# Will this change to a Trainium2 kernel pass its check?

The kernel runs 3 model parts in a row (electra, cnx2, lstm) on the 8 cores of one Trainium2 chip. It is written with Tile and Bass and kept as a source tree under src/, which a build step joins into one file. The check builds it, runs it in the instruction-level simulator with the race detector on, and compares the outputs with a reference. The source before the change passes.

## The change

~~~diff
--- a/src/common/weave.py
+++ b/src/common/weave.py
@@ -31,8 +31,8 @@
             while quanta and name in self.stages:
                 self.step(name)
                 quanta -= 1
-    def race(self):
+    def race(self, quanta):
         while self.stages:
             for name in reversed([*self.stages]):
-                self.step(name)
+                self.window(name, quanta)
 
--- a/src/lstm/chain.py
+++ b/src/lstm/chain.py
@@ -31,10 +31,11 @@
                     side.add(names[c], tail.tail(env, c, projection.ps))
         side.share(EMITS, 3 if i < 4 else 1)
         warm(env, 1 if any(n in side.stages for n in names) else 6)
-        side.share(names, 2)
+        for name in names:
+            side.window(name, 2)
     warm(env, 6)
     projection.step(STEPS - 1)
     side.finish(*EMITS)
     side.add(names[-1], tail.tail(env, len(CHUNKS) - 1, projection.ps))
-    side.race()
+    side.race(2)
 
--- a/src/lstm/tail.py
+++ b/src/lstm/tail.py
@@ -2,6 +2,7 @@
 from src.common.norms import inverse_root
 from src.common.transposes import flip
 from src.common.vectors import column
+from src.common.weave import AWAY
 from src.lstm.config import BANKS, CHUNKS, EPS, HT, KT, OWN, SEQ, slot
 from src.lstm.plan import HID
 def tiles(env, i):
@@ -27,7 +28,7 @@
     nc.vector.tensor_tensor(t("z")[:], ps[:], t("res")[:], ALU.add)
     nc.vector.bn_stats(t("stats")[:], t("z")[:])
     env.exchange.gather(t("all_stats")[:], t("stats")[:], "R p c -> S p R c")
-    yield
+    yield AWAY
     small, zn, znT, out = t("small"), t("zn"), t("znT"), t("hin")
     nc.vector.bn_aggr(small[:, 0:2], t("all_stats")[:].rearrange("p r c -> p (r c)"))
     inverse_root(env, small[:, 2:3], small[:, 1:2], EPS)
@@ -38,7 +39,7 @@
     flip(env, znT[0:64, 1:2, :], [t("znb")[:, 128:192]], BANKS["flip"], nc.vector.tensor_copy)
     pairs = [(out[:, 0:8, :], znT[:, 0, :]), (out[:, 8:12, :], znT[0:64, 1, :])]
     env.exchange.send(pairs, out[:], repeat="R (b u) n -> S (R u) b n", sizes={"u": 16})
-    yield
+    yield AWAY
     for m in range(HT):
         ups = env.arena.turn(BANKS["up"], [128, n], name="lup")
         for kt in range(KT):
~~~

## Review

Nothing has been read so far beyond the change itself. This look opens src/common/weave.py whole: what do window, share, step, finish and race do before the change, and what does a yielded AWAY mean to them?

~~~text
$ cat -n src/common/weave.py | sed -n '1,60p'
1	DONE, AWAY = object(), object()
2	def run_all(stage):
3	    for _ in stage:
4	        pass
5	class Side:
6	    def __init__(self):
7	        self.stages = {}
8	    def add(self, name, stage):
9	        assert name not in self.stages, name
10	        self.stages[name] = stage
11	    def step(self, name):
12	        got = next(self.stages[name], DONE)
13	        if got is DONE:
14	            del self.stages[name]
15	        return got
16	    def go(self, name, quanta=1):
17	        for _ in range(quanta):
18	            if name not in self.stages:
19	                return
20	            self.step(name)
21	    def window(self, name, quanta):
22	        for _ in range(quanta):
23	            if name not in self.stages or self.step(name) in (AWAY, DONE):
24	                return
25	    def finish(self, *names):
26	        for name in names:
27	            while name in self.stages:
28	                self.step(name)
29	    def share(self, names, quanta):
30	        for name in names:
31	            while quanta and name in self.stages:
32	                self.step(name)
33	                quanta -= 1
34	    def race(self):
35	        while self.stages:
36	            for name in reversed([*self.stages]):
37	                self.step(name)
~~~

src/common/weave.py lines 21 to 33 show that window stops a stage at AWAY, while share spends its quanta on names in order. This look opens src/lstm/chain.py: how are EMITS, names and the projection steps ordered in each iteration, and when is each tail added?

~~~text
$ cat -n src/lstm/chain.py | sed -n '1,60p'
1	from src.cnx2 import emit
2	from src.common.env import ACT
3	from src.common.warm import warm
4	from src.electra import emit as e_emit
5	from src.electra.config import SECOND
6	from src.lstm import recur, tail
7	from src.lstm.config import CHUNKS, STEPS
8	EMITS = ("cnx2 emit", "electra emit a", "electra emit b")
9	def run(env):
10	    side, projection = env.side, tail.Projection(env)
11	    side.finish("electra b")
12	    env.nc.scalar.preload_act_table(ACT.Sigmoid)
13	    side.finish("lstm prepare")
14	    side.add("cnx2 emit", emit.emit(env))
15	    side.add("electra emit b", e_emit.emit(env, SECOND))
16	    side.add("unpack", emit.unpack(env))
17	    warm(env, 4)
18	    side.go("unpack")
19	    env.stream.advance("l_xin_2")
20	    names = [f"tail {c}" for c in range(len(CHUNKS))]
21	    ps = recur.drive(env, 0)
22	    for i in range(STEPS):
23	        recur.step(env, i, ps)
24	        side.go("unpack", 1)
25	        if i + 1 < STEPS:
26	            ps = recur.drive(env, i + 1)
27	        if i > 0:
28	            projection.step(i - 1)
29	            for c, (first, steps) in enumerate(CHUNKS):
30	                if first + steps == i:
31	                    side.add(names[c], tail.tail(env, c, projection.ps))
32	        side.share(EMITS, 3 if i < 4 else 1)
33	        warm(env, 1 if any(n in side.stages for n in names) else 6)
34	        side.share(names, 2)
35	    warm(env, 6)
36	    projection.step(STEPS - 1)
37	    side.finish(*EMITS)
38	    side.add(names[-1], tail.tail(env, len(CHUNKS) - 1, projection.ps))
39	    side.race()
~~~

src/lstm/chain.py lines 22 to 39 show that share gave up to two steps in total to the tails, first name first; now each tail gets a window of two. This look opens src/lstm/tail.py: which tiles, PSUM banks and exchanges does one tail use, and where are its yields?

~~~text
$ cat -n src/lstm/tail.py | sed -n '1,75p'
1	from src.common.env import ACT, ALU
2	from src.common.norms import inverse_root
3	from src.common.transposes import flip
4	from src.common.vectors import column
5	from src.lstm.config import BANKS, CHUNKS, EPS, HT, KT, OWN, SEQ, slot
6	from src.lstm.plan import HID
7	def tiles(env, i):
8	    return lambda name: env.tile(f"l_{name}_{i}")
9	def bias_row(env, ps, n, bias):
10	    env.nc.tensor.matmul(ps, lhsT=env.tile("ones")[0:1, :n], rhs=bias, start=True, stop=False)
11	class Projection:
12	    def __init__(self, env):
13	        self.env, self.ps = env, None
14	    def step(self, i):
15	        env, nc = self.env, self.env.nc
16	        first, steps = next(c for c in CHUNKS if c[0] <= i < sum(c))
17	        if i == first:
18	            self.ps = env.arena.turn(BANKS["proj"], [steps * SEQ, OWN], name="proj")
19	        out = self.ps[(i - first) * SEQ : (i - first + 1) * SEQ, :]
20	        bias_row(env, out, SEQ, env.tile("l_bo")[:])
21	        for kt in range(KT):
22	            q, b = slot(kt)
23	            nc.tensor.matmul(out, lhsT=env.tile("l_trail")[:, i + 1, q, b, :], rhs=env.tile("l_wo")[:, kt, :], start=False, stop=kt == KT - 1)
24	def tail(env, i, ps):
25	    nc, t, (first, steps) = env.nc, tiles(env, i), CHUNKS[i]
26	    n, rows = steps * SEQ, slice(first * SEQ, (first + steps) * SEQ)
27	    nc.vector.tensor_tensor(t("z")[:], ps[:], t("res")[:], ALU.add)
28	    nc.vector.bn_stats(t("stats")[:], t("z")[:])
29	    env.exchange.gather(t("all_stats")[:], t("stats")[:], "R p c -> S p R c")
30	    yield
31	    small, zn, znT, out = t("small"), t("zn"), t("znT"), t("hin")
32	    nc.vector.bn_aggr(small[:, 0:2], t("all_stats")[:].rearrange("p r c -> p (r c)"))
33	    inverse_root(env, small[:, 2:3], small[:, 1:2], EPS)
34	    nc.vector.tensor_scalar(zn[:], t("z")[:], small[:, 0:1], small[:, 2:3], op0=ALU.subtract, op1=ALU.mult)
35	    nc.vector.tensor_tensor(zn[:], zn[:], env.tile("l_g")[:n, :], ALU.mult)
36	    nc.vector.tensor_tensor(t("znb")[:], zn[:], env.tile("l_b")[:n, :], ALU.add)
37	    flip(env, znT[:, 0:1, :], [t("znb")[:, 0:128]], BANKS["flip"], nc.vector.tensor_copy)
38	    flip(env, znT[0:64, 1:2, :], [t("znb")[:, 128:192]], BANKS["flip"], nc.vector.tensor_copy)
39	    pairs = [(out[:, 0:8, :], znT[:, 0, :]), (out[:, 8:12, :], znT[0:64, 1, :])]
40	    env.exchange.send(pairs, out[:], repeat="R (b u) n -> S (R u) b n", sizes={"u": 16})
41	    yield
42	    for m in range(HT):
43	        ups = env.arena.turn(BANKS["up"], [128, n], name="lup")
44	        for kt in range(KT):
45	            nc.tensor.matmul(ups[:], lhsT=env.tile("l_up")[:, kt, m * 128 : (m + 1) * 128], rhs=out[:, kt, :], start=kt == 0, stop=kt == KT - 1)
46	        nc.scalar.activation(t("hid")[:, m, :], ups[:], ACT.Relu, bias=column(env, "l_hid", HID, "lstm_b_mup")[:, m : m + 1])
47	        if n > 32:
48	            env.exchange.gather(t("hall")[:, :, m, :], t("hid")[:, m, :], "R p n -> S p R n")
49	            yield
50	    if n == 32:
51	        env.exchange.gather(t("hall")[:], t("hid")[:], "R p m n -> S p R m n")
52	        yield
53	    ys = env.arena.turn(BANKS["down"], [n, OWN], name="ldown")
54	    bias_row(env, ys[:], n, env.tile("l_bdown")[:])
55	    for m in range(HT):
56	        for r in range(8):
57	            nc.tensor.matmul(ys[:], lhsT=t("hall")[:, r, m, :], rhs=env.tile("l_down")[:, HT * r + m, :], start=False, stop=(m, r) == (HT - 1, 7))
58	        if m < HT - 1:
59	            yield
60	    nc.vector.tensor_tensor(t("y")[:], ys[:], t("z")[:], ALU.add)
61	    every = env.dram["y2"]
62	    env.exchange.collect(every[rows, :], lambda r: every[rows, r * OWN : (r + 1) * OWN], t("y")[:], env.outs[2][rows, :])
~~~

This look opens src/lstm/config.py: what are CHUNKS, STEPS, BANKS, SEQ, OWN and slot, so that the number of tails alive together can be worked out?

~~~text
$ cat -n src/lstm/config.py | sed -n '1,60p'
1	D, GATES, SEQ, STEPS, OWN = 1536, 4, 32, 12, 192
2	GROUPS, WIDE, SLIM = 4, 48, 16
3	KT = 12
4	XK = 6
5	HIDDEN, MINE = 3072, 384
6	HT = MINE // 128
7	EPS = 1e-5
8	SPLIT = ("core_a", "core_b", "hbm")
9	SHARDS = {
10	    "lstm_h0": (None, SPLIT),
11	    "lstm_c0": (None, SPLIT),
12	    "lstm_w_o": (None, SPLIT),
13	    "lstm_b_o": (SPLIT,),
14	    "lstm_g_m": (SPLIT,),
15	    "lstm_b_m": (SPLIT,),
16	    "lstm_w_mup": (None, SPLIT),
17	    "lstm_b_mup": (SPLIT,),
18	    "lstm_w_mdown": (None, SPLIT),
19	    "lstm_b_mdown": (SPLIT,),
20	}
21	CHUNKS = ((0, 4), (4, 4), (8, 3), (11, 1))
22	BANKS = {"prepare": (5, 6), "gates": (0, 1), "proj": (2, 3), "flip": (4,), "up": (5,), "down": (6,)}
23	def slot(kt):
24	    j, t = divmod(kt, 3)
25	    return (2 * j + t, 0) if t < 2 else (2 * j, 1)
~~~

src/lstm/tail.py lines 53 to 62 hold the ldown tile of bank 6 open across two yields, and src/lstm/config.py gives CHUNKS of 4, 4, 3 and 1 steps. Hazards now: two tails open in bank 6, exchange semaphores out of order. Where is arena.turn defined, and who calls it?

~~~text
$ grep -rnE 'def turn|\.turn\(|def gather|def send|def collect|class Arena|class Exchange' src
src/electra/project.py:15:    ps = env.arena.turn(PROJECT["qk"], [128, part.cols], name="qk")
src/electra/rows.py:31:    ps = env.arena.turn(part.banks["up"], [128, GROUP, n], name="up")
src/electra/attend.py:7:        ps = env.arena.turn(part.banks["scores"], [128, 2, 512], name="scores")
src/electra/attend.py:22:        ps = env.arena.turn(part.banks["keys"], [128, part.cols], name="keys")
src/electra/attend.py:31:        ps = env.arena.turn(part.banks["mix"], [n, 4, 65], name="mix")
src/electra/attend.py:39:def send(env, part):
src/electra/load.py:29:    vectors.turn(env, "e_chan", PROJECT["vectors"])
src/cnx2/mlp.py:15:    ps = [env.arena.turn(BANKS["up"], [128, 8, OWN], name="up") for _ in range(HT)]
src/cnx2/mlp.py:50:        banks = [env.arena.turn(BANKS["down"], [128, n], name="down") for _ in piece]
src/cnx2/conv.py:9:    u = env.arena.turn(BANKS["piece"], [128, len(piece), OWN], name="conv")
src/cnx2/fold.py:8:    ps = env.arena.turn(BANKS["piece"], [128, len(piece), got.shape[3]], name="fold")
src/cnx2/load.py:24:    vectors.turn(env, "c_chan", BANKS["prepare"])
src/cnx2/load.py:26:    vectors.turn(env, "c_hid", BANKS["prepare"])
src/common/arena.py:28:class Arena:
src/common/arena.py:50:    def turn(self, banks, shape, dtype=F32, name="turn"):
src/common/transposes.py:5:    ps = env.arena.turn(banks, [width, len(blocks), n + n % 2], BF16, name="flip")
src/common/vectors.py:17:def turn(env, name, banks):
src/common/vectors.py:32:    ps = env.arena.turn(banks, [128, tiles], name="bias")
src/common/exchange.py:5:class Exchange:
src/common/exchange.py:16:    def send(self, pairs, landing, key=None, **pattern):
src/common/exchange.py:26:    def gather(self, out, in_, pattern, landing=None, **how):
src/common/exchange.py:30:    def collect(self, landing, spot, in_, out):
src/common/norms.py:38:                self.mean = self.env.arena.turn(self.banks, [128, n], name="mean")
src/common/norms.py:47:        v = env.arena.turn(self.banks, [n, 1], name="var")
src/common/norms.py:55:        self.rstd = env.arena.turn(self.banks, [128, n], name="rstd")
src/lstm/recur.py:6:def send(env, i):
src/lstm/recur.py:13:    ps = env.arena.turn(BANKS["gates"], [128, GATES, WIDE], name="gates")
src/lstm/tail.py:18:            self.ps = env.arena.turn(BANKS["proj"], [steps * SEQ, OWN], name="proj")
src/lstm/tail.py:43:        ups = env.arena.turn(BANKS["up"], [128, n], name="lup")
src/lstm/tail.py:53:    ys = env.arena.turn(BANKS["down"], [n, OWN], name="ldown")
src/lstm/load.py:35:    vectors.turn(env, "l_hid", BANKS["prepare"])
~~~

The grep placed turn at src/common/arena.py line 50, with callers in electra, cnx2, common and lstm files, lstm/tail.py lines 18, 43 and 53 among them. This look opens src/common/arena.py: does turn give a bank a new tile at once, and what becomes of the tile that held it?

~~~text
$ cat -n src/common/arena.py | sed -n '1,75p'
1	import concourse.bass as bass
2	from src.common.env import BF16, F32
3	SBUF_BYTES = 207 * 1024
4	BANK_BYTES = 2048
5	BANKS = 8
6	SIZE = {BF16: 2, F32: 4}
7	def width(shape, dtype):
8	    n = SIZE[dtype]
9	    for d in shape[1:]:
10	        n *= d
11	    return -(-n // 32) * 32
12	def lay_out(plan, order):
13	    at = {stage: i for i, stage in enumerate(order)}
14	    placed, offsets = [], {}
15	    for name, (shape, dtype, first, last) in sorted(plan.items(), key=lambda kv: (-width(*kv[1][:2]), kv[0])):
16	        a, b, w = at[first], at[last], width(shape, dtype)
17	        assert a <= b, name
18	        busy = sorted((lo, hi) for lo, hi, c, d in placed if not (d < a or b < c))
19	        spot = 0
20	        for lo, hi in busy:
21	            if spot + w <= lo:
22	                break
23	            spot = max(spot, hi)
24	        offsets[name] = spot
25	        placed.append((spot, spot + w, a, b))
26	        assert spot + w <= SBUF_BYTES, f"{name}: SBUF is full at {spot + w}"
27	    return offsets, max(hi for _, hi, _, _ in placed)
28	class Arena:
29	    def __init__(self, tc, stack, plan, order):
30	        self.plan, self.tiles, self.lasting = plan, {}, {}
31	        self.offsets, self.used = lay_out(plan, order)
32	        self.sbuf = stack.enter_context(tc.tile_pool(name="arena", bufs=1))
33	        self.psum = stack.enter_context(tc.tile_pool(name="banks", bufs=1, space=bass.MemoryType.PSUM))
34	        self.turns = {}
35	    def tile(self, name):
36	        if name not in self.tiles:
37	            shape, dtype, _, _ = self.plan[name]
38	            self.tiles[name] = self.sbuf.tile(list(shape), dtype, name=name, tag=name, offset=self.offsets[name])
39	        return self.tiles[name]
40	    def bank(self, at, shape, dtype=F32, name="bank"):
41	        assert at * BANK_BYTES + width(shape, dtype) <= BANKS * BANK_BYTES
42	        return self.psum.tile(list(shape), dtype, name=f"{name}_{at}", tag=f"{name}_{at}_{self.count()}", offset=at * BANK_BYTES)
43	    def fixed(self, key, at, shape, dtype=F32):
44	        if key not in self.lasting:
45	            self.lasting[key] = self.bank(at, shape, dtype, name=key)
46	        return self.lasting[key]
47	    def count(self):
48	        self.turns["n"] = self.turns.get("n", 0) + 1
49	        return self.turns["n"]
50	    def turn(self, banks, shape, dtype=F32, name="turn"):
51	        k = self.turns[banks] = self.turns.get(banks, -1) + 1
52	        return self.bank(banks[k % len(banks)], shape, dtype, name)
~~~

src/common/arena.py lines 40 to 52 give each turn a fresh tag at the bank's fixed offset, with no release there. This look opens src/common/exchange.py, named by the grep: how do send, gather and collect pick their semaphores, and does the order of tails matter to them?

~~~text
$ cat -n src/common/exchange.py | sed -n '1,60p'
1	from contextlib import ExitStack
2	from concourse import mybir
3	from concourse.replica_groups import get_cc_xor_peer_info
4	from src.common.env import CORES, GROUPS
5	class Exchange:
6	    def __init__(self, env):
7	        self.env, self.stack, self.round, self.taken = env, None, None, 0
8	        self.sent = {}
9	    def open(self, sems, landings, stream=None):
10	        self.stack, self.taken = ExitStack(), 0
11	        self.round = self.stack.enter_context(self.env.tc.collective(replica_groups=GROUPS, shared_outs=landings, sems=sems, stream=stream))
12	    def close(self):
13	        assert self.taken == len(self.round.sems), (self.taken, len(self.round.sems))
14	        self.stack.close()
15	        self.round = None
16	    def send(self, pairs, landing, key=None, **pattern):
17	        sem, total, sent = self.round.sems[self.taken], 0, self.sent.setdefault(key or landing.tensor.name, [])
18	        self.taken += 1
19	        for out, in_ in pairs:
20	            total += self.round.remote_dma_broadcast_einops(out, in_, remote_sem=sem, **pattern)
21	            sent.append(self.round.last_trigger)
22	        self.round.wait_inc(sem, total, acquire=[landing])
23	    def read_early(self, reader, key):
24	        for trigger in self.sent[key]:
25	            self.env.tc.declare_no_dep(reader.ins, trigger.ins, reason="the arrival covers the data of every core")
26	    def gather(self, out, in_, pattern, landing=None, **how):
27	        self.send([(out, in_)], out if landing is None else landing, repeat=pattern, **how)
28	    def scatter(self, out, in_, pattern, landing=None, **how):
29	        self.send([(out, in_)], out if landing is None else landing, rearrange=pattern, **how)
30	    def collect(self, landing, spot, in_, out):
31	        nc, sem = self.env.nc, self.round.sems[self.taken]
32	        self.taken += 1
33	        ways = [[get_cc_xor_peer_info(chip + r, r) for r in range(CORES)] for chip in range(0, 128, CORES)]
34	        counts = {tuple(way.peer_dma_mask.bit_count() for way in chip) for chip in ways}
35	        assert len(counts) == 1, counts
36	        for arm in self.env.tc.SwitchCoreId([mybir.EngineType.Pool, mybir.EngineType.SP], n=128):
37	            rank = arm.logical % CORES
38	            way = ways[arm.logical // CORES][rank]
39	            how = dict(pid=way.peer_pid, routing_id=way.peer_routing_id, dma_engine_mask=way.peer_dma_mask)
40	            self.round.remote_dma(spot(rank), in_, remote_sem=sem, **how)
41	            if rank == 0:
42	                self.round.wait_inc(sem, sum(*counts), acquire=[landing])
43	                nc.sync.dma_start(out=out, in_=landing)
~~~

src/common/exchange.py lines 17 to 18 take semaphores in call order. This look asks, over the whole of src/, where exchange rounds are opened and closed, and where their semaphores are listed or numbered: can two exchanges of one round share a semaphore?

~~~text
$ grep -rnE 'sems|exchange\.(open|close)|semaphore' src
src/schedule.py:44:    env.exchange.open(3 + 2 * (2 * len(PIECES) + 1) + 1, [env.tile(n)[:] for n in names] + [y0[:, :]])
src/schedule.py:50:    env.exchange.open(len(PIECES) + 2 + 1 + STEPS + 1 + sum(4 if steps == 1 else 6 for _, steps in CHUNKS), [env.tile(n)[:] for n in names] + [env.dram["y0"][:, :], y1[:, :], mine[:, :], y2[:, :]], stream="lstm")
src/schedule.py:52:    env.exchange.close()
src/schedule.py:77:        env.exchange.close()
src/common/stream.py:11:        self.rings = [[env.tc.alloc_semaphore(f"stream_{k}_{n}") for n in range(RING)] for k in range(2)]
src/common/exchange.py:9:    def open(self, sems, landings, stream=None):
src/common/exchange.py:11:        self.round = self.stack.enter_context(self.env.tc.collective(replica_groups=GROUPS, shared_outs=landings, sems=sems, stream=stream))
src/common/exchange.py:13:        assert self.taken == len(self.round.sems), (self.taken, len(self.round.sems))
src/common/exchange.py:17:        sem, total, sent = self.round.sems[self.taken], 0, self.sent.setdefault(key or landing.tensor.name, [])
src/common/exchange.py:31:        nc, sem = self.env.nc, self.round.sems[self.taken]
src/common/pipeline.py:4:    def __init__(self, env, semaphores):
src/common/pipeline.py:5:        self.env, self.sems, self.counts = env, semaphores, dict.fromkeys(semaphores, 0)
src/common/pipeline.py:16:        inst.then_inc(self.sems[engine], 1)
src/common/pipeline.py:17:        return self.sems[engine], self.counts[engine]
src/common/pipeline.py:41:        return {(self.sems[e], self.counts[e]): [t[:] for t in tiles.values()] for e, tiles in self.touched.items()}
src/common/pipeline.py:45:        self.sems = {engine: env.tc.alloc_semaphore(f"{name}_{engine}") for engine in ("tensor", "scalar", "vector")}
src/common/pipeline.py:50:            section = Section(self.env, self.sems)
~~~

src/common/exchange.py lines 17, 18 and 31, 32 take a fresh index per exchange and src/schedule.py line 50 sizes the list. This look opens src/schedule.py: which order and stages surround the lstm chain?

~~~text
$ cat -n src/schedule.py | sed -n '1,80p'
1	from src.cnx2 import chain as c_chain
2	from src.cnx2 import load as c_load
3	from src.cnx2 import mlp as c_mlp
4	from src.cnx2.config import PIECES, SHARDS as C_SHARDS
5	from src.cnx2.plan import PLAN as C_PLAN, STAGES as C_STAGES
6	from src.common import consts
7	from src.common.arena import Arena
8	from src.common.env import BF16
9	from src.common.exchange import Exchange
10	from src.common.pipeline import Pipeline
11	from src.common.stream import LIMIT, Stream
12	from src.common.warm import warm
13	from src.common.weave import Side
14	from src.electra import chain as e_chain
15	from src.electra import load as e_load
16	from src.electra import project as e_project
17	from src.electra.config import SHARDS as E_SHARDS
18	from src.electra.plan import PLAN as E_PLAN
19	from src.lstm import chain as l_chain
20	from src.lstm import load as l_load
21	from src.lstm import recur as l_recur
22	from src.lstm.config import CHUNKS, SHARDS as L_SHARDS, STEPS
23	from src.lstm.plan import PLAN as L_PLAN, STAGES as L_STAGES
24	SHARDS = E_SHARDS | C_SHARDS | L_SHARDS
25	ORDER = ["start", "c_load", "e_project", "e_attend_a", "e_rows_a", *C_STAGES, *L_STAGES, "end"]
26	PLAN = consts.PLAN | E_PLAN | C_PLAN | L_PLAN
27	LATE = {"e_attend_b": "c_up_0", "e_rows_b": "c_emit", "e_emit_a": "l_recur", "e_emit_b": "l_recur", "c_emit_": "l_recur"}
28	def settle(plan):
29	    early = {"e_attend_b": "e_rows_a", "e_rows_b": "e_rows_a", "e_emit_a": "c_conv_0", "e_emit_b": "c_conv_0", "c_emit": "c_fold_1"}
30	    return {name: (shape, dtype, early.get(first, first), LATE.get(last, last)) for name, (shape, dtype, first, last) in plan.items()}
31	def plan_loads(env):
32	    ll = l_load.loads(env)
33	    small, now = e_load.loads(env)
34	    env.stream.vectors(small + c_load.vector_loads(env))
35	    env.stream.vectors_later = {"e_got_a": ll["small"]}
36	    env.stream.load(now)
37	    rest = c_load.loads(env, 0) + c_load.loads(env, 1) + ll["in"] + ll["back"] + ll["out"] + ll["up"] + ll["down"]
38	    sizes = {"e_got_a": 3.6, "c_edges": 1.2, "c_hall_0_2": 0.6, "c_sizes_0": 0.5, "c_got_0_2": 1.3, "c_hall_1_2": 0.8, "c_sizes_1": 0.5}
39	    env.stream.plan({key: (mb * 1e6, LIMIT) for key, mb in sizes.items()} | {"l_xin_2": (0, 300_000)}, rest)
40	def open_first_round(env):
41	    y0 = env.dram["y0"] = env.nc.dram_tensor("y0_rows", [640, 512], BF16)
42	    names = ["e_got_a", "c_edges", "e_got_b", "c_sizes_0", "c_sizes_1"]
43	    names += [f"c_{t}_{b}_{p}" for t in ("hall", "got") for b in range(2) for p in range(len(PIECES))]
44	    env.exchange.open(3 + 2 * (2 * len(PIECES) + 1) + 1, [env.tile(n)[:] for n in names] + [y0[:, :]])
45	def open_second_round(env):
46	    y1 = env.dram["y1"] = env.nc.dram_tensor("y1_rows", [384, 768], BF16)
47	    mine = env.dram["y1_mine"] = env.nc.dram_tensor("y1_mine", [384, 192], BF16)
48	    y2 = env.dram["y2"] = env.nc.dram_tensor("y2_rows", [384, 1536], BF16)
49	    names = ["l_xin_0", "l_xin_1", "l_xin_2", "l_trail", *(f"l_{t}_{i}" for i in range(len(CHUNKS)) for t in ("all_stats", "hin", "hall"))]
50	    env.exchange.open(len(PIECES) + 2 + 1 + STEPS + 1 + sum(4 if steps == 1 else 6 for _, steps in CHUNKS), [env.tile(n)[:] for n in names] + [env.dram["y0"][:, :], y1[:, :], mine[:, :], y2[:, :]], stream="lstm")
51	def next_round(env):
52	    env.exchange.close()
53	    open_second_round(env)
54	    l_recur.share_first(env)
55	def run(env, stack):
56	    nc, tc = env.nc, env.tc
57	    env.arena = Arena(tc, stack, settle(PLAN), ORDER)
58	    print("SBUF bytes per partition:", env.arena.used)
59	    env.exchange, env.stream, env.side = Exchange(env), Stream(env), Side()
60	    env.next_round = lambda: next_round(env)
61	    env.pipes = {name: Pipeline(env, name) for name in ("chain", "side")}
62	    with tc.manual_schedule():
63	        e_load.first(env)
64	        consts.make(env)
65	        warm(env, 11)
66	        env.ranks = {"sync": nc.sync.partition_id(), "vector": nc.vector.partition_id(), "gpsimd": nc.gpsimd.partition_id()}
67	        e_project.set_ones(env)
68	        c_load.edges(env)
69	        c_mlp.clear_edges(env)
70	        l_load.clear_pads(env)
71	        open_first_round(env)
72	        plan_loads(env)
73	        e_chain.run(env)
74	        c_chain.run(env)
75	        env.side.add("lstm prepare", l_load.prepare(env))
76	        l_chain.run(env)
77	        env.exchange.close()
~~~

src/schedule.py enters manual_schedule at line 62 and runs the three chains inside it. This look asks which docs pages describe manual_schedule and pool tiles with an offset.

~~~text
$ grep -rnE 'manual_schedule|pool\.tile\(.*offset|released tile|slot_waits|still (in use|live)' docs
(library or docs, not printed)
~~~

The docs grep pointed to programming-models/02-tile.md lines 48 to 56 and 184 to 194. This look reads the first range: what happens to the earlier tile once another takes its bytes?

~~~text
$ cat -n docs/trainium-docs/programming-models/02-tile.md | sed -n '44,72p'
(library or docs, not printed)
~~~

For tiles placed with offset=, 02-tile.md has a first write wait for the last use of earlier tiles on the same bytes. The docs grep pointed to 02-tile.md lines 184 to 194 for the manual schedule. This look asks what a manual schedule does when an instruction waits on one that was written later on the same engine.

~~~text
$ cat -n docs/trainium-docs/programming-models/02-tile.md | sed -n '180,225p'
(library or docs, not printed)
~~~

02-tile.md says that, in a manual schedule, a compile stops as a deadlock where an instruction needs a pool slot and nothing but a later instruction of its own engine frees it (line 206); a waiting instruction also delays those written after it on its engine (line 205). Steps counted from src/lstm/tail.py, weave.py and chain.py put two ldown tiles open in bank 6.

## Verdict

1. The change replaces one shared budget of two tail steps by a two-step window per tail, ended early at the first two yields of tail.py; race now gives up to two steps per turn.
2. Before, tails 0 and 1 ended in the loop at i=7 and i=11; the race alternated single steps, so tail 3 (n=32, six segments) closed ldown in round six just before tail 2 (n=96, eight segments) opened it.
3. Now tail 1 runs segment 1 at i=8, 2 at i=9, 3 and 4 at i=10, 5 and 6 at i=11; tail 2 runs segment 1 at i=11.
4. Race round one: tail 3 segment 1, tail 2 segment 2, tail 1 segments 7 and 8. Round two: tail 3 segment 2, tail 2 segments 3 and 4. Round three: tail 3 segments 3 and 4, opening ldown; tail 2 segments 5 and 6, opening another ldown.
5. BANKS["down"] is (6,), and arena.py places both at the same offset. Tail 2's bias_row must await tail 3's last use, the add into y, which needs tensor matmuls written later. manual_schedule keeps the written order, and a waiting instruction delays those written after it on its engine (02-tile.md line 205), so the wait cannot end.
6. Closed: exchange.py takes a fresh semaphore per exchange, with the number unchanged; gates use banks 0 and 1.
7. Open: the release code itself was not read. The deadlock weighs most.

Forecast: deadlock.

## The check

~~~text
tile_stack_electra_cnx2_lstm.py: 37 modules, 1365 lines
E   concourse.bass_interp.DeadlockException: Deadlock detected!
E   Tile ldown_6_4526 (needed by I-4527, InstMatmult from src/lstm/tail.py:11) is waiting for a slot of tag 'ldown_6_146' of pool 'banks' (bufs=1); live tiles on the bytes of that tag's free slots: ldown_6_4500.
E   If tiles on the same bytes must be live at the same time, give one of them other bytes, for example with offset= or a larger ring window.
Core 0 deadlocked waiting for tile slot ldown_6_4526 (space=PSUM, bytes=262144, tag=Some("ldown_6_146_banks_98")) in I-4527
(cores stuck: [0]; every core's waits and its program are in check.log)
1 failed
~~~

## Finding the cause

The check stopped in Tile's scheduler: ldown_6_4526 waits for ldown_6_4500, first needed at src/lstm/tail.py line 11, as traced. src/lstm/plan.py has not been printed so far; which stages do the last tail tiles there cover?

~~~text
$ cat -n src/lstm/plan.py | sed -n '38,44p'
38	        f"l_znT_{i}": ([128, 2, n], BF16, "l_recur", "l_tail"),
39	        f"l_hin_{i}": ([128, KT, n], BF16, "c_fold_1", "l_tail"),
40	        f"l_hid_{i}": ([128, HT, n], BF16, "l_recur", "l_tail"),
41	        f"l_hall_{i}": ([128, 8, HT, n], BF16, "c_fold_1", "l_tail"),
42	        f"l_y_{i}": ([n, OWN], BF16, "l_recur", "l_tail"),
43	    }
44	STAGES = ["l_recur", "l_tail"]
~~~

The scheduler message names instruction I-4527 for ldown_6_4526; this look asks check.log which instructions stand parked.

~~~text
$ grep -rnE 'ldown|lup_|proj_|gates_|tail.py' check.log
3:Core 0, ins I-4528, InstMatmult from src/lstm/tail.py:58 deadlocked waiting for instruction I-4527, InstMatmult from src/lstm/tail.py:11 to start in instruction I-4528
4:Core 0, ins I-4529, InstMatmult from src/lstm/tail.py:58 deadlocked waiting for instruction I-4528, InstMatmult from src/lstm/tail.py:58 to start in instruction I-4529
5:Core 0, ins I-4530, InstMatmult from src/lstm/tail.py:58 deadlocked waiting for instruction I-4529, InstMatmult from src/lstm/tail.py:58 to start in instruction I-4530
6:Core 0, ins I-4531, InstMatmult from src/lstm/tail.py:58 deadlocked waiting for instruction I-4530, InstMatmult from src/lstm/tail.py:58 to start in instruction I-4531
7:Core 0, ins I-4532, InstMatmult from src/lstm/tail.py:58 deadlocked waiting for instruction I-4531, InstMatmult from src/lstm/tail.py:58 to start in instruction I-4532
8:Core 0, ins I-4533, InstMatmult from src/lstm/tail.py:58 deadlocked waiting for instruction I-4532, InstMatmult from src/lstm/tail.py:58 to start in instruction I-4533
9:Core 0, ins I-4534, InstMatmult from src/lstm/tail.py:58 deadlocked waiting for instruction I-4533, InstMatmult from src/lstm/tail.py:58 to start in instruction I-4534
10:Core 0, ins I-4535, InstMatmult from src/lstm/tail.py:58 deadlocked waiting for instruction I-4534, InstMatmult from src/lstm/tail.py:58 to start in instruction I-4535
11:Core 0, ins I-4536, InstMatmult from src/lstm/tail.py:58 deadlocked waiting for instruction I-4535, InstMatmult from src/lstm/tail.py:58 to start in instruction I-4536
12:Core 0, ins I-4537, InstMatmult from src/lstm/tail.py:58 deadlocked waiting for instruction I-4536, InstMatmult from src/lstm/tail.py:58 to start in instruction I-4537
13:Core 0, ins I-4538, InstMatmult from src/lstm/tail.py:58 deadlocked waiting for instruction I-4537, InstMatmult from src/lstm/tail.py:58 to start in instruction I-4538
14:Core 0, ins I-4539, InstMatmult from src/lstm/tail.py:58 deadlocked waiting for instruction I-4538, InstMatmult from src/lstm/tail.py:58 to start in instruction I-4539
15:Core 0, ins I-4540, InstMatmult from src/lstm/tail.py:58 deadlocked waiting for instruction I-4539, InstMatmult from src/lstm/tail.py:58 to start in instruction I-4540
16:Core 0, ins I-4541, InstMatmult from src/lstm/tail.py:58 deadlocked waiting for instruction I-4540, InstMatmult from src/lstm/tail.py:58 to start in instruction I-4541
17:Core 0, ins I-4542, InstMatmult from src/lstm/tail.py:58 deadlocked waiting for instruction I-4541, InstMatmult from src/lstm/tail.py:58 to start in instruction I-4542
18:Core 0, ins I-4543, InstMatmult from src/lstm/tail.py:58 deadlocked waiting for instruction I-4542, InstMatmult from src/lstm/tail.py:58 to start in instruction I-4543
19:Core 0, ins I-4544, InstMatmult from src/lstm/tail.py:58 deadlocked waiting for instruction I-4543, InstMatmult from src/lstm/tail.py:58 to start in instruction I-4544
[cut]
~~~

A second bank for ldown is wanted, and banks 0 and 1 hold the gates until the last step; this look asks over src/ who reads the banks of BANKS.

~~~text
$ grep -rnE 'BANKS\[' src
src/cnx2/mlp.py:15:    ps = [env.arena.turn(BANKS["up"], [128, 8, OWN], name="up") for _ in range(HT)]
src/cnx2/mlp.py:35:    ps = env.arena.bank(BANKS["total"], [128, 8 * HT], name="total")
src/cnx2/mlp.py:50:        banks = [env.arena.turn(BANKS["down"], [128, n], name="down") for _ in piece]
src/cnx2/conv.py:5:    return ColumnNorm(env, f"c_n_{b}", BANKS["sums"], chan(env, f"g_a{b}"), EPS)
src/cnx2/conv.py:9:    u = env.arena.turn(BANKS["piece"], [128, len(piece), OWN], name="conv")
src/cnx2/fold.py:8:    ps = env.arena.turn(BANKS["piece"], [128, len(piece), got.shape[3]], name="fold")
src/cnx2/load.py:24:    vectors.turn(env, "c_chan", BANKS["prepare"])
src/cnx2/load.py:26:    vectors.turn(env, "c_hid", BANKS["prepare"])
src/cnx2/load.py:36:    vectors.add_through(env, hid(env, f"b_up{b}"), env.tile(f"c_up_{b}"), chan(env, f"b_a{b}", "bf"), BANKS["prepare"])
src/lstm/recur.py:13:    ps = env.arena.turn(BANKS["gates"], [128, GATES, WIDE], name="gates")
src/lstm/tail.py:19:            self.ps = env.arena.turn(BANKS["proj"], [steps * SEQ, OWN], name="proj")
src/lstm/tail.py:38:    flip(env, znT[:, 0:1, :], [t("znb")[:, 0:128]], BANKS["flip"], nc.vector.tensor_copy)
src/lstm/tail.py:39:    flip(env, znT[0:64, 1:2, :], [t("znb")[:, 128:192]], BANKS["flip"], nc.vector.tensor_copy)
src/lstm/tail.py:44:        ups = env.arena.turn(BANKS["up"], [128, n], name="lup")
src/lstm/tail.py:54:    ys = env.arena.turn(BANKS["down"], [n, OWN], name="ldown")
src/lstm/load.py:35:    vectors.turn(env, "l_hid", BANKS["prepare"])
~~~

The plan lines 38 to 42 give five kinds of tail tile a name per tail, living through l_tail; check.log lines 3 to 19 show matmuls parked in a chain behind I-4527; the BANKS grep shows gates turned at src/lstm/recur.py line 13 alone. Does a second ldown bank, turned in opening order, let tails 3 and 2 be open together?

The message names ldown_6_4526, needed by I-4527, the bias_row matmul of src/lstm/tail.py line 11, with ldown_6_4500 live on the bytes. Both lie in bank 6, since BANKS["down"] is (6,). Steps put tail 3 first: in round three of the race it opens ldown and yields after m=0; then tail 2 takes its segments 5 and 6 and opens its own ldown. Tail 3's remaining ldown matmuls are written later on the tensor engine, which issues in written order, so the wait never ends. The per-tail windows of src/lstm/chain.py had put tail 2 one segment ahead when race(2) began. Openings go 0, 1, 3, 2, so banks (6, 0) separate tails 3 and 2; bank 0 has no gates tile opened after i=11.

~~~diff
--- a/src/lstm/config.py
+++ b/src/lstm/config.py
@@ -19,7 +19,7 @@
     "lstm_b_mdown": (SPLIT,),
 }
 CHUNKS = ((0, 4), (4, 4), (8, 3), (11, 1))
-BANKS = {"prepare": (5, 6), "gates": (0, 1), "proj": (2, 3), "flip": (4,), "up": (5,), "down": (6,)}
+BANKS = {"prepare": (5, 6), "gates": (0, 1), "proj": (2, 3), "flip": (4,), "up": (5,), "down": (6, 0)}
 def slot(kt):
     j, t = divmod(kt, 3)
     return (2 * j + t, 0) if t < 2 else (2 * j, 1)
~~~

The build likely orders every instruction and the check likely passes: tail 0 takes bank 6, tail 1 bank 0 at i=11 after the last drive, tail 3 bank 6, and tail 2 bank 0 once tail 1 has closed in race round one.

~~~text
tile_stack_electra_cnx2_lstm.py: 37 modules, 1365 lines
Relative error of output 0 in the simulator: 2.749e-03
Relative error of output 1 in the simulator: 4.247e-03
Relative error of output 2 in the simulator: 5.148e-03
1 passed
~~~

## Why

The per-tail windows in src/lstm/chain.py run tail 2's first segment at i=11, before race(2). In the race's round three, tail 3 opens its ldown tile (src/lstm/tail.py) and yields before its last matmuls; tail 2 then opens another. BANKS["down"] was (6,), so both lay in bank 6. Tail 2's bias_row matmul waited for the bytes of tail 3's tile, still live, while tail 3's remaining ldown matmuls stood later on the tensor engine under manual_schedule. Tile's scheduler stopped the build, naming ldown_6_4526 as waiting and ldown_6_4500 as live. With only BANKS["down"] then changed to (6, 0), the check passed; no run separates the windows from race(2). In these versions, two ldown tiles open at once in one bank failed, while closing one before the next opened there, or separate banks for those open together, held.

Read before the verdict: src/common/weave.py:1-60, src/lstm/chain.py:1-60, src/lstm/tail.py:1-75, src/lstm/config.py:1-60, src/common/arena.py:1-75, src/common/exchange.py:1-60, src/schedule.py:1-80, docs/trainium-docs/programming-models/02-tile.md:44-72, docs/trainium-docs/programming-models/02-tile.md:180-225.
